# Will this change to a Trainium2 kernel pass its check?

The kernel runs 3 model parts in a row (bitnet, griffin, tinyllama) on the 8 cores of one Trainium2 chip. It is written with Tile and Bass and kept as a source tree under src/, which a build step joins into one file. The check builds it, runs it in the instruction-level simulator with the race detector on, and compares the outputs with a reference. The source before the change passes.

## The change

~~~diff
--- a/src/bitnet/layer.py
+++ b/src/bitnet/layer.py
@@ -1,5 +1,6 @@
 from src.bitnet import angles, attend, embed, ffn, qkv, wo
 from src.bitnet.config import D, SCALE
+from src.bitnet.weights import load_last_head
 from src.common.base import OP
 from src.common.consts import Consts
 from src.common.exchange import exchange
@@ -10,6 +11,7 @@
 from src.windows import AFTER_MIX, IN_BRANCHES, IN_UP, START
 def load(k):
     x, gain = embed.load_input(k)
+    k.last_head = load_last_head(k)
     k.rank = Rank(k.nc.sync)
     k.stream.window(START)
     k.rank_dve = Rank(k.nc.vector)
@@ -38,7 +40,7 @@
     w, last, chunks = k.stream, [k.tile(f"b_{n}4T") for n in "kv"], [k.tile(f"b_mix{i}") for i in range(3)]
     tables, keys, values = pair_keys_values(k, hT, rstd, table)
     rope0 = qkv.query(k, 0, hT, w["b_wq"])
-    share = qkv.project_all(k, "kv", hT, w["b_w4"], slice(0, 2 * qkv.KV_SHARE))
+    share = qkv.project_all(k, "kv", hT, k.last_head, slice(0, 2 * qkv.KV_SHARE))
     query0 = rope0.finish(tables)
     with exchange(k, last) as ex:
         qkv.send_last_head(k, ex, share, last)
--- a/src/bitnet/plan.py
+++ b/src/bitnet/plan.py
@@ -29,7 +29,7 @@
     *[(f"b_{n}_all", [P, T], F32, 1, 2) for n in ("cos", "sin")],
     *[(f"b_{n}_half", [P, HALF], F32, 1, 2) for n in ("cos", "sin")],
     *[(f"b_w{n}_0", [P, TILES, P], BF, 0, 1) for n in "kv"],
-    ("b_w4_0", [P, TILES, 2 * KV_SHARE], BF, 0, 2),
+    ("b_w4", [P, TILES, 2 * KV_SHARE], BF, 0, 2),
     *weight_plan("b_wq", TILES, OWN, 4, 0, 2),
     *weight_plan("b_wo", TILES, OWN, 4, 0, 3),
     *ROWS,
--- a/src/bitnet/weights.py
+++ b/src/bitnet/weights.py
@@ -1,14 +1,16 @@
 from src.bitnet.config import KV_SHARE, OWN_HIDDEN, REST, REST_AT, SHARED, TILES, TWO
 from src.common.base import P
-from src.common.stream import by_rows
+from src.common.kernel import Rank
+from src.common.stream import Weight, by_rows
 def rows_of(k, weight, columns):
     return k.ins[weight][:, columns].rearrange("(p k) c -> p k c", k=TILES)
 def pair_head(weight):
     return lambda k: [lambda tile: [(tile[:], rows_of(k, weight, k.rank.shared(P)))]]
-def last_head(k):
-    columns = k.rank.own(KV_SHARE, 4 * P)
-    halves = (("bitnet_w_k", 0), ("bitnet_w_v", KV_SHARE))
-    return [lambda tile: [(tile[:, :, at : at + KV_SHARE], rows_of(k, n, columns)) for n, at in halves]]
+def load_last_head(k):
+    tile, columns = k.tile("b_w4"), Rank(k.nc.scalar).own(KV_SHARE, 4 * P)
+    for n, at in (("bitnet_w_k", 0), ("bitnet_w_v", KV_SHARE)):
+        k.nc.scalar.dma_start(out=tile[:, :, at : at + KV_SHARE], in_=rows_of(k, n, columns))
+    return Weight([tile], TILES)
 def own_columns(k, w):
     return [(0, w[:, k.rank.own(TWO)]), (TWO, w[:, k.rank.shared(P, SHARED)])]
 def model_columns(weight, parts, **how):
@@ -45,7 +47,6 @@
 LOADS = [
     ("b_wk", pair_head("bitnet_w_k")),
     ("b_wv", pair_head("bitnet_w_v")),
-    ("b_w4", last_head),
     ("b_wq", model_columns("bitnet_w_q", 4, pattern="(p k) c -> p k c", k=TILES)),
     ("b_wo", model_columns("bitnet_w_o", 4)),
     ("b_wg", model_rows("bitnet_w_gate", 4)),
--- a/src/windows.py
+++ b/src/windows.py
@@ -1,7 +1,7 @@
 from src.common.base import BF, F32
 START, AFTER_MIX, IN_UP, IN_BRANCHES, IN_GATES, IN_UP2, IN_DOWN2, IN_PROJECT = range(8)
 WINDOWS = [
-    ["b_wk", "b_wv", "b_wq", "b_w4", "b_wo", "b_wg:3"],
+    ["b_wk", "b_wv", "b_wq", "b_wo", "b_wg:3"],
     ["b_wg:2", "b_wu:2"],
     ["b_wu:3", "b_wd", "g_wu", "g_wy", "g_wo", "g_wr"],
     ["g_wi", "g_wg:2"],
~~~

## Review

The diff moves the load of b_w4 from the weight stream to a direct DMA on k.nc.scalar through load_last_head. This grep starts from the names in the diff: where are b_w4, last_head, the stream's Weight class and the Rank class defined or used in src/?

~~~text
$ grep -rnE 'b_w4|last_head|Weight\(|class Rank|class Weight|Rank\(|project_all|weight_plan' src
src/griffin/plan.py:3:from src.common.stream import weight_plan
src/griffin/plan.py:7:    *weight_plan("g_wu", 16, OWN, 2, 2, 6),
src/griffin/plan.py:8:    *weight_plan("g_wy", 16, OWN, 2, 2, 6),
src/griffin/plan.py:9:    *weight_plan("g_wr", 16, OWN, 2, 3, 7),
src/griffin/plan.py:10:    *weight_plan("g_wi", 16, OWN, 2, 3, 7),
src/griffin/plan.py:11:    *weight_plan("g_wo", 16, OWN, 2, 3, 8),
src/griffin/plan.py:12:    *weight_plan("g_wg", 16, OWN_HIDDEN, 4, 4, 9),
src/griffin/plan.py:13:    *weight_plan("g_wup", 16, OWN_HIDDEN, 4, 5, 9),
src/griffin/plan.py:14:    *weight_plan("g_wd", 32, OWN, 4, 5, 10),
src/windows.py:4:    ["b_wk", "b_wv", "b_wq", "b_w4", "b_wo", "b_wg:3"],
src/common/stream.py:4:def weight_plan(name, tiles, columns, parts, born, dies):
src/common/stream.py:11:class Weight:
src/common/stream.py:31:        weight = self.done.setdefault(name, Weight([], 0))
src/common/kernel.py:2:class Rank:
src/tinyllama/plan.py:2:from src.common.stream import weight_plan
src/tinyllama/plan.py:5:    *weight_plan("t_wq", 16, 512, 2, 9, 11),
src/tinyllama/plan.py:6:    *weight_plan("t_wk", 16, 64, 1, 9, 11),
src/tinyllama/plan.py:7:    *weight_plan("t_wv", 16, 64, 1, 9, 11),
src/tinyllama/plan.py:8:    *weight_plan("t_wo", 16, OWN, 1, 10, 13),
src/bitnet/layer.py:13:    k.rank = Rank(k.nc.sync)
src/bitnet/layer.py:15:    k.rank_dve = Rank(k.nc.vector)
src/bitnet/layer.py:31:    rope = qkv.Rope(k, 0, "b_kT0", qkv.project_all(k, "kv", hT, w["b_wk"]))
src/bitnet/layer.py:32:    k.nc.scalar.copy(vT[:], qkv.project_all(k, "kv", hT, w["b_wv"]))
src/bitnet/layer.py:41:    share = qkv.project_all(k, "kv", hT, w["b_w4"], slice(0, 2 * qkv.KV_SHARE))
src/bitnet/layer.py:44:        qkv.send_last_head(k, ex, share, last)
src/bitnet/plan.py:4:from src.common.stream import weight_plan
src/bitnet/plan.py:32:    ("b_w4_0", [P, TILES, 2 * KV_SHARE], BF, 0, 2),
src/bitnet/plan.py:33:    *weight_plan("b_wq", TILES, OWN, 4, 0, 2),
src/bitnet/plan.py:34:    *weight_plan("b_wo", TILES, OWN, 4, 0, 3),
src/bitnet/weights.py:8:def last_head(k):
src/bitnet/weights.py:48:    ("b_w4", last_head),
src/bitnet/ffn.py:14:    return Weight(tiles, 4)
src/bitnet/qkv.py:7:def project_all(k, use, hT, weights, columns=slice(0, P)):
src/bitnet/qkv.py:11:def send_last_head(k, ex, ps, gathered):
src/bitnet/qkv.py:34:    return Rope(k, 2 + i, f"b_qT{i}", project_all(k, "q", hT, weights, slice(i * P, (i + 1) * P)))
~~~

The names are defined in src/common/stream.py (Weight at line 11), src/common/kernel.py (Rank at line 2) and src/bitnet/weights.py; b_w4 is read at src/bitnet/layer.py line 41. From the Weight and stream hits: how does the stream issue a load, on which engine, and what does Weight expect of its constructor and tiles?

~~~text
$ cat -n src/common/stream.py | sed -n '1,60p'
1	from src.common.base import BF, P
2	from src.common.exchange import reads_gathered
3	RING = 24
4	def weight_plan(name, tiles, columns, parts, born, dies):
5	    return [(f"{name}_{i}", [P, n, columns], BF, born, dies) for i, (_, n) in enumerate(cut(tiles, parts))]
6	def landed_plan(windows: dict):
7	    return [(f"landed{n}", [1, 8], dtype, 0, 99) for n, dtype in windows.items()]
8	def cut(tiles, parts):
9	    step = -(-tiles // parts)
10	    return [(first, min(step, tiles - first)) for first in range(0, tiles, step)]
11	class Weight:
12	    def __init__(self, tiles, step):
13	        self.tiles, self.step = tiles, step
14	    def __call__(self, tile, columns=slice(None)):
15	        return self.tiles[tile // self.step][:, tile % self.step, columns]
16	class Stream:
17	    def __init__(self, k, loads, windows):
18	        self.k, self.done, self.count = k, {}, 0
19	        self.sems = [k.tc.alloc_semaphore(f"stream{i}") for i in range(RING)]
20	        self.loads, self.windows = dict(loads), windows
21	        assert set(self.loads) == {n.partition(":")[0] for w in windows for n in w}
22	    def issue(self, tile, pairs, reads=()):
23	        k, sem = self.k, self.sems[self.count % RING]
24	        self.count += 1
25	        with k.tc.tile_critical(name=f"load{self.count}", done={(sem, 16 * len(pairs)): [t[:] for t in (tile, *reads)]}):
26	            for out, in_ in pairs:
27	                k.nc.sync.dma_start(out=out, in_=in_).then_inc(sem, 16)
28	    def load(self, item):
29	        name, _, count = item.partition(":")
30	        makers = self.loads[name](self.k)
31	        weight = self.done.setdefault(name, Weight([], 0))
32	        first = len(weight.tiles)
33	        for i in range(first, first + int(count) if count else len(makers)):
34	            tile = self.k.tile(f"{name}_{i}")
35	            self.issue(tile, makers[i](tile))
36	            weight.tiles.append(tile)
37	            weight.step = weight.tiles[0].shape[1]
38	    def window(self, n, after=None):
39	        if after is not None:
40	            tile = self.k.tile(f"landed{n}")
41	            reads_gathered(self.k, self.k.nc.sync.dma_start(out=tile[:], in_=after[0:1, 0:8]))
42	        for item in self.windows[n]:
43	            self.load(item)
44	    def __getitem__(self, name: str):
45	        return self.done[name]
46	def by_rows(pieces, parts, pattern="(k p) c -> p k c", **sizes):
47	    views = [(at, v.rearrange(pattern, **(sizes or dict(p=P))), v.shape[1]) for at, v in pieces]
48	    def part(first, n):
49	        return lambda tile: [(tile[:, :, at : at + width], v[:, first : first + n, :]) for at, v, width in views]
50	    return [part(first, n) for first, n in cut(views[0][1].shape[1], parts)]
51	def sliced(weight, parts):
52	    return lambda k: by_rows([(0, k.ins[weight][:, :])], parts)
53	def grouped(weight, group, parts):
54	    def load(k):
55	        view = k.ins[weight].rearrange("(r p i) c -> p r (i c)", p=P, i=group)
56	        ranks = view.shape[1]
57	        def part(first, n):
58	            return lambda tile: [(tile[:].rearrange("p (r i) c -> p r (i c)", i=group), view[:, first : first + n])]
59	        return [part(first, n) for first, n in cut(ranks, parts)]
60	    return load
~~~

The same grep pointed to src/common/kernel.py line 2 for class Rank, which the change now builds on k.nc.scalar. What does Rank do on its engine, and how does k.tile find a name such as b_w4?

~~~text
$ cat -n src/common/kernel.py | sed -n '1,70p'
1	from src.common.base import ds
2	class Rank:
3	    def __init__(self, engine):
4	        self.pid = engine.partition_id()
5	        self.pair = self.pid // 2
6	        self.half = self.pid % 2
7	        self.other = (self.pid + 1) % 2
8	    def own(self, width: int, base: int = 0):
9	        return ds(self.pid * width + base, width)
10	    @staticmethod
11	    def at(value, width: int):
12	        return ds(value, width)
13	    def shared(self, width: int, base: int = 0):
14	        return ds(self.pair * width + base, width)
15	class Kernel:
16	    def __init__(self, tc, ins, outs, arena):
17	        self.tc, self.nc, self.ins, self.outs, self.arena = tc, tc.nc, ins, outs, arena
18	        self.turn, self.sections, self.section_sems = 0, {}, {}
19	    def section_semaphore(self, engine):
20	        self.sections[engine] = n = self.sections.get(engine, 0) + 1
21	        key = engine, n % 2
22	        if key not in self.section_sems:
23	            self.section_sems[key] = self.tc.alloc_semaphore(f"section_{engine}{n % 2}")
24	        return self.section_sems[key]
25	    def tile(self, name):
26	        return self.arena.tile(name)
~~~

The same grep pointed to src/bitnet/layer.py lines 13, 15, 31, 32 and 41, around the last two of the diff's three hunks in that file. In which order are the embed load, the new scalar load, the Rank on sync and the first window issued, and what stands before the use of b_w4?

~~~text
$ cat -n src/bitnet/layer.py | sed -n '1,65p'
1	from src.bitnet import angles, attend, embed, ffn, qkv, wo
2	from src.bitnet.config import D, SCALE
3	from src.common.base import OP
4	from src.common.consts import Consts
5	from src.common.exchange import exchange
6	from src.common.handover import HandOver
7	from src.common.kernel import Rank
8	from src.common.norms import Rstd
9	from src.common.warm import keep_warm, prepare
10	from src.windows import AFTER_MIX, IN_BRANCHES, IN_UP, START
11	def load(k):
12	    x, gain = embed.load_input(k)
13	    k.rank = Rank(k.nc.sync)
14	    k.stream.window(START)
15	    k.rank_dve = Rank(k.nc.vector)
16	    k.consts = Consts(k)
17	    mask = attend.make_mask(k)
18	    prepare(k)
19	    table = angles.load_angles(k)
20	    angles.double(k, table)
21	    return x, gain, table, mask
22	def turned_input(k, x, gain):
23	    k.sums = k.tile("b_ss")
24	    embed.squares(k, x, 0, "act")
25	    embed.squares(k, x, 1, "dve")
26	    hT = embed.turn_input(k, x, gain)
27	    embed.squares(k, x, 2, "act")
28	    return hT, embed.norm(k)
29	def pair_keys_values(k, hT, rstd, table):
30	    w, vT = k.stream, k.tile("b_vT")
31	    rope = qkv.Rope(k, 0, "b_kT0", qkv.project_all(k, "kv", hT, w["b_wk"]))
32	    k.nc.scalar.copy(vT[:], qkv.project_all(k, "kv", hT, w["b_wv"]))
33	    k.scaled_sign = k.tile("b_scaled_sign")
34	    k.nc.vector.tensor_scalar(k.scaled_sign[:], k.consts.sign[:], SCALE**0.5, None, op0=OP.mult)
35	    tables = angles.turn_angles(k, table, embed.spread_norm(k, rstd))
36	    return tables, rope.finish(tables), qkv.turn_values(k, 0, vT, rstd)
37	def attention(k, hT, rstd, table, mask):
38	    w, last, chunks = k.stream, [k.tile(f"b_{n}4T") for n in "kv"], [k.tile(f"b_mix{i}") for i in range(3)]
39	    tables, keys, values = pair_keys_values(k, hT, rstd, table)
40	    rope0 = qkv.query(k, 0, hT, w["b_wq"])
41	    share = qkv.project_all(k, "kv", hT, w["b_w4"], slice(0, 2 * qkv.KV_SHARE))
42	    query0 = rope0.finish(tables)
43	    with exchange(k, last) as ex:
44	        qkv.send_last_head(k, ex, share, last)
45	    banks0 = attend.scores(k, 0, query0, keys)
46	    half_tables, k.mask, half = angles.half_tables(k, tables), attend.half_mask(k, mask), k.tile("b_hT_half")
47	    embed.take_half(k, half[:], hT)
48	    rows0 = attend.rows(k, 0, banks0)
49	    rope1 = qkv.query(k, 1, hT, w["b_wq"])
50	    query1 = rope1.finish(tables)
51	    turned0 = attend.turn(k, 0, rows0)
52	    rope2 = qkv.query(k, 2, half, w["b_wq"])
53	    with exchange(k, chunks) as ex:
54	        last_keys = qkv.Rope(k, 1, "b_kT1", last[0], in_psum=False).finish(tables)
55	        ex.gather(chunks[0][:], attend.mix(k, 0, turned0, values)[:])
56	        query2 = rope2.finish(half_tables)
57	        banks1 = attend.scores(k, 1, query1, keys)
58	        last_values = qkv.turn_values(k, 1, last[1], rstd)
59	        rows1 = attend.rows(k, 1, banks1)
60	        rows2 = attend.rows(k, 2, attend.scores(k, 2, query2, last_keys))
61	        ex.gather(chunks[1][:], attend.mix(k, 1, attend.turn(k, 1, rows1), values)[:])
62	        mixed = attend.mix(k, 2, attend.turn(k, 2, rows2), last_values)
63	        ex.gather(chunks[2][:].rearrange("p a (b t) -> p (a b) t", b=2), mixed[:])
64	    return chunks
65	def feed_forward(k, x1, handover, meanwhile):
~~~

src/common/stream.py lines 22-27 issued b_w4 on nc.sync inside tile_critical with a ring of 24 semaphores; kernel.py lines 3-7 read the partition on the given engine; layer.py line 12 calls embed.load_input before it. Which plain DMAs and critical sections does src/ hold, by engine?

~~~text
$ grep -rnE 'dma_start|tile_critical|then_inc|partition_id|nc\.scalar\.(wait|load|reg)|wait_ge' src
src/common/section.py:9:        self.guard = self.k.tc.tile_critical(name=self.name, done=self.done)
src/common/section.py:13:        inst.then_inc(self.sems[engine], 1)
src/common/section.py:18:            on.wait_ge(self.sems[engine], value)
src/common/outputs.py:7:                k.nc.sync.dma_start(out=out, in_=source)
src/common/stream.py:25:        with k.tc.tile_critical(name=f"load{self.count}", done={(sem, 16 * len(pairs)): [t[:] for t in (tile, *reads)]}):
src/common/stream.py:27:                k.nc.sync.dma_start(out=out, in_=in_).then_inc(sem, 16)
src/common/stream.py:41:            reads_gathered(self.k, self.k.nc.sync.dma_start(out=tile[:], in_=after[0:1, 0:8]))
src/common/kernel.py:4:        self.pid = engine.partition_id()
src/bitnet/angles.py:8:        k.nc.gpsimd.dma_start(out=tile[:, i, 0:2, 0:64], in_=a[0:256, :].rearrange("(t p) c -> p t c", p=P))
src/bitnet/angles.py:9:        k.nc.gpsimd.dma_start(out=tile[0:64, i, 2:3, 0:64], in_=a[256:320, :].rearrange("(t p) c -> p t c", p=64))
src/bitnet/embed.py:10:        k.nc.scalar.dma_start(out=tile[:n, :], in_=x[t0 : t0 + n, :])
src/bitnet/embed.py:12:    k.nc.scalar.dma_start(out=gain[:], in_=k.ins["bitnet_g_a"].rearrange("(p k) -> p k", k=TILES))
~~~

layer.py line 12 places embed.load_input directly ahead of the new load_last_head call in the diff, and kernel.py line 4 shows Rank reads partition_id on its engine. Which tiles and queues does load_input use, and does any of its work already stand on k.nc.scalar?

~~~text
$ cat -n src/bitnet/embed.py | sed -n '1,50p'
1	from src.bitnet.config import D, HALF, HALF_TOKENS, SHARED, T, TILES, TOKENS, TWO
2	from src.common.base import AF, OP, P
3	from src.common.exchange import reads_gathered
4	from src.common.norms import rstd_columns, spread
5	from src.common.transpose import evacuate, transpose
6	def load_input(k):
7	    x = k.ins["bitnet_x"]
8	    tiles = [k.tile(f"b_x{t}") for t in range(3)]
9	    for tile, (t0, n) in zip(tiles, TOKENS):
10	        k.nc.scalar.dma_start(out=tile[:n, :], in_=x[t0 : t0 + n, :])
11	    gain = k.tile("b_gain_bf")
12	    k.nc.scalar.dma_start(out=gain[:], in_=k.ins["bitnet_g_a"].rearrange("(p k) -> p k", k=TILES))
13	    return tiles, gain
14	def load_own_input(k):
15	    x, own, shared = k.ins["bitnet_x"], k.tile("b_xown"), k.tile("b_xshared")
16	    columns = k.rank.own(TWO)
17	    two = x[0:256, columns].rearrange("(t p) c -> p t c", p=P)
18	    k.stream.issue(own, [(own[:, 0:2, :], two), (own[0:64, 2, :], x[256:320, columns])])
19	    half = k.rank.half * HALF
20	    pairs = [(shared[:n, t, :], x[k.rank.at(half + t0, n), k.rank.shared(P, SHARED)]) for t, (t0, n) in enumerate(HALF_TOKENS)]
21	    k.stream.issue(shared, pairs)
22	    return own, shared
23	def turn_input(k, tiles, gain_bf):
24	    nc = k.nc
25	    out, gain = k.tile("b_hT"), k.tile("b_gain")
26	    nc.vector.tensor_copy(gain[:], gain_bf[:])
27	    strided = [x[:, :].rearrange("t (p k) -> t p k", k=TILES) for x in tiles]
28	    banks = [k.arena.half("turn")[:, 0 : 3 * T].rearrange("p (j t) -> p j t", j=3) for _ in range(7)]
29	    for t, (t0, n) in enumerate(TOKENS):
30	        for b, bank in enumerate(banks):
31	            tiles_of_bank = range(3 * b, min(3 * b + 3, TILES))
32	            for j in tiles_of_bank:
33	                transpose(k, bank[:, j % 3, t0 : t0 + n], strided[t][:n, :, j])
34	            if t == 2:
35	                for j in tiles_of_bank:
36	                    evacuate(k, out[:, j, :], bank[:, j % 3, :], gain[:, j : j + 1], engine=("dve", "act")[b % 2])
37	    return out
38	def squares(k, tiles, t, engine):
39	    n, junk, total = TOKENS[t][1], k.tile(f"b_junk{t}"), k.sums
40	    x = tiles[t][:n, :]
41	    if engine == "dve":
42	        k.nc.vector.scalar_tensor_tensor(junk[:n, :], x, 1.0, x, op0=OP.mult, op1=OP.mult, accum_out=total[:n, t : t + 1])
43	    else:
44	        k.nc.scalar.activation(junk[:n, :], x, AF.Square, accum_out=total[:n, t : t + 1])
45	def norm(k):
46	    out = k.tile("b_rstd")
47	    rstd_columns(k, out[:, 0:2], k.sums[:, 0:2], D)
48	    rstd_columns(k, out[0:64, 2:3], k.sums[0:64, 2:3], D)
49	    return out
50	def spread_norm(k, rstd):
~~~

layer.py line 41 passes the weight to qkv.project_all, which the first grep placed at src/bitnet/qkv.py line 7. How does project_all call the Weight, and does it hold the reads in a critical section that would need its own wait for b_w4?

~~~text
$ cat -n src/bitnet/qkv.py | sed -n '1,40p'
1	from src.bitnet.config import KV_SHARE, T, TILES, TOKENS
2	from src.common.base import P
3	from src.common.exchange import GATHER_ROWS
4	from src.common.linear import project
5	from src.common.rope import rotate, swap
6	from src.common.transpose import evacuate, transpose
7	def project_all(k, use, hT, weights, columns=slice(0, P)):
8	    ps = k.arena.bank(use)[: columns.stop - columns.start, 0 : hT.shape[2]]
9	    project(k, ps, weights, columns, [(j, hT[:, j, :]) for j in range(TILES)])
10	    return ps
11	def send_last_head(k, ex, ps, gathered):
12	    mine = k.tile("b_kv4_mine")
13	    evacuate(k, mine[:], ps, engine="act")
14	    for i, out in enumerate(gathered):
15	        ex.gather(out[:], mine[i * KV_SHARE : (i + 1) * KV_SHARE, :], GATHER_ROWS)
16	def turn_values(k, i, vT, rstd):
17	    out, ps = k.tile(f"b_v{i}"), k.arena.half("vt")
18	    for t, (t0, n) in enumerate(TOKENS):
19	        transpose(k, ps[:n, t * P : (t + 1) * P], vT[:, t0 : t0 + n])
20	    for t, (t0, n) in enumerate(TOKENS):
21	        evacuate(k, out[:n, t, :], ps[:n, t * P : (t + 1) * P], rstd[:n, t : t + 1], engine=("dve", "act", "dve")[t])
22	    return out
23	def scratch(k, i, width=T):
24	    return [k.tile(f"b_rope_{n}{i}")[:, 0:width] for n in ("sw", "a", "b")]
25	class Rope:
26	    def __init__(self, k, n, name, heads, in_psum=True):
27	        self.k, self.name, self.heads, self.scratch = k, name, heads, scratch(k, n, heads.shape[1])
28	        swap(k, self.scratch[0], heads, in_psum)
29	    def finish(self, tables):
30	        out = self.k.tile(self.name)
31	        rotate(self.k, out[:], self.heads, tables, self.scratch)
32	        return out
33	def query(k, i, hT, weights):
34	    return Rope(k, 2 + i, f"b_qT{i}", project_all(k, "q", hT, weights, slice(i * P, (i + 1) * P)))
~~~

embed.py lines 9-12 issue four plain DMAs on nc.scalar before the new load; qkv.py line 9 hands the weight to project from src.common.linear. Hazards: unordered matmul reads, stream ring shift, SBUF placement. Is the weight read inside a guarded section, and what waits for its tiles?

~~~text
$ cat -n src/common/linear.py | sed -n '1,45p'
1	from src.common.exchange import reads_gathered
2	class Output:
3	    def __init__(self, view, weights, columns, fresh=True):
4	        self.view, self.weights, self.columns, self.started = view, weights, columns, not fresh
5	        self.shared = view.shape[-1] * 2 <= 512
6	    def add(self, k, sources, last, in_section=False):
7	        for n, (tile, moving) in enumerate(sources):
8	            stop = last and n == len(sources) - 1
9	            weights = self.weights(tile, self.columns)[: moving.shape[0]]
10	            inst = k.nc.tensor.matmul(self.view, weights, moving, start=not self.started, stop=stop, skip_group_check=self.shared)
11	            if not in_section:
12	                reads_gathered(k, inst)
13	            self.started = True
14	        return inst
15	def project(k, view, weights, columns, sources):
16	    Output(view, weights, columns).add(k, sources, True)
17	def waves(k, outputs, chunks, early, done):
18	    for sources in chunks[:early]:
19	        for out in outputs:
20	            out.add(k, sources, False)
21	    rest = [s for sources in chunks[early:] for s in sources]
22	    for i, out in enumerate(outputs):
23	        out.add(k, rest, True)
24	        done(i)
~~~

stream.py line 25 gives tile_critical a done map of a ring semaphore and 16 per pair, and taking b_w4 out shifts every later load by one ring slot. Where does the library define tile_critical?

~~~text
$ grep -rnE 'tile_critical|\bdone\b|def alloc_semaphore|sem_clear|dma_sem|DMA.*lane|def partition_id' lib/concourse
(library or docs, not printed)
~~~

The plan line in the diff keeps shape and lifetime 0 to 2 but renames the tile to b_w4. Where does src/ build the arena that k.tile asks, and does placement use the plan's order, names or lifetimes, so that bytes could move?

~~~text
$ grep -rnE 'class Arena|born|dies|sort|offset|def tile|PLAN' src
src/main.py:4:def tile_stack_bitnet_griffin_tinyllama_kernel(tc, ins: dict, outs: list) -> None:
src/griffin/plan.py:6:PLAN = [
src/schedule.py:5:from src.bitnet.plan import PLAN as BITNET
src/schedule.py:15:from src.griffin.plan import PLAN as GRIFFIN
src/schedule.py:20:from src.tinyllama.plan import PLAN as TINYLLAMA
src/schedule.py:22:PLAN = [*consts.PLAN, *warm.PLAN, *landed_plan(LANDED), *vectors.plan(VECTOR_ROWS), *BITNET, *GRIFFIN, *TINYLLAMA]
src/schedule.py:46:        k = Kernel(tc, ins, outs, Arena(sbuf, psum, PLAN, BANKS))
src/common/warm.py:4:PLAN = [("warm_zeros", [P, WIDTH], BF, 0, 99)]
src/common/section.py:28:            for (engine, value), tiles in sorted(self.tiles.items()):
src/common/arena.py:5:    def __init__(self, name, shape, dtype, born, dies):
src/common/arena.py:6:        self.name, self.shape, self.dtype, self.born, self.dies = name, list(shape), dtype, born, dies
src/common/arena.py:11:        self.offset = None
src/common/arena.py:14:    for e in sorted(entries, key=lambda e: (-e.size, e.born, e.name)):
src/common/arena.py:16:        for other in sorted((o for o in done if o.born <= e.dies and e.born <= o.dies), key=lambda o: o.offset):
src/common/arena.py:17:            if other.offset - spot >= e.size:
src/common/arena.py:19:            spot = max(spot, other.offset + other.size)
src/common/arena.py:20:        e.offset = spot
src/common/arena.py:25:class Arena:
src/common/arena.py:31:    def tile(self, name: str):
src/common/arena.py:33:        return self.sbuf.tile(e.shape, e.dtype, name=name, tag=name, offset=e.offset)
src/common/arena.py:38:        return self.psum.tile(shape, dtype, name=f"{name}_{n}", tag=f"{name}_{bank}", offset=bank * BANK_BYTES)
src/common/arena.py:42:    return [sum(e.size for e in entries if e.born <= s <= e.dies) for s in range(14)]
src/common/stream.py:4:def weight_plan(name, tiles, columns, parts, born, dies):
src/common/stream.py:5:    return [(f"{name}_{i}", [P, n, columns], BF, born, dies) for i, (_, n) in enumerate(cut(tiles, parts))]
src/common/consts.py:3:PLAN = [
src/common/norms.py:50:def rstd_plan(prefix, tokens, born, dies):
src/common/norms.py:52:        (prefix + "_cols", [P, 3], F32, born, born),
src/common/norms.py:53:        (prefix + "_diag", [P, tokens], F32, born, born),
src/common/norms.py:54:        (prefix + "_r", [P, tokens], F32, born, dies),
src/common/kernel.py:25:    def tile(self, name):
src/tinyllama/plan.py:4:PLAN = [
src/build.py:89:            self.edits.append((n.lineno, n.col_offset, n.end_col_offset, new))
src/build.py:95:                self.edit(n.lineno, n.col_offset, n.id, new)
src/build.py:103:                        self.edits.append((a.lineno, a.col_offset, a.end_col_offset, f"{a.name} as {self.prefix}{short}"))
src/build.py:105:                        self.edits.append((a.lineno, a.col_offset, a.end_col_offset, f"{a.name}, {short} as {self.prefix}{short}"))
src/build.py:108:            self.edits.append((n.lineno, n.col_offset, n.end_col_offset, "global " + ", ".join(self.prefix + x for x in n.names)))
src/build.py:112:            self.edit(n.lineno, line.index(n.name.encode(), line.index(b"class " if isinstance(n, ast.ClassDef) else b"def ", n.col_offset) + 4), n.name, self.prefix + n.name)
src/build.py:147:        for line, col, old, new in sorted(set(self.edits), reverse=True):
src/build.py:184:        for x in (*m.imports, *sorted(m.strong)):
src/bitnet/result.py:18:def tiles(k):
(41 lines in all)
~~~

arena.py line 14 sorts on size, born and name and embeds no plan order; linear.py lines 10-12 pass every project matmul to reads_gathered; the library defines tile_critical at tile_rust.pyi line 849. What does reads_gathered do to a matmul's waits?

~~~text
$ cat -n src/common/exchange.py | sed -n '1,70p'
1	from contextlib import contextmanager
2	from concourse.replica_groups import get_cc_xor_peer_info
3	from concourse import mybir
4	from src.common.base import GROUP, RANKS
5	GATHER = "R p c -> S p R c"
6	GATHER_TOKENS = "R p t c -> S p t R c"
7	GATHER_ROWS = "R p c -> S (R p) c"
8	SENDS = "sends"
9	class Exchange:
10	    def __init__(self, k, cc):
11	        self.k, self.cc, self.used = k, cc, 0
12	    def _next(self):
13	        self.used += 1
14	        return self.cc.sems[self.used - 1]
15	    def gather(self, dst, src, pattern=GATHER, **sizes):
16	        sem = self._next()
17	        inc = self.cc.remote_dma_broadcast_einops(dst, src, remote_sem=sem, repeat=pattern, sizes=sizes or None)
18	        self.k.tc.add_to_no_dep_group(SENDS, self.cc.last_trigger.ins)
19	        self.cc.wait_inc(sem, inc, acquire=[dst])
20	    def to_first(self, whole, pairs):
21	        sem, pool = self._next(), [mybir.EngineType.Pool]
22	        for arm in self.k.tc.SwitchCoreId(pool):
23	            rank = arm.logical % RANKS
24	            if rank:
25	                to = get_cc_xor_peer_info(arm.logical, rank, node_id_4=arm.node_id_4)
26	                for slot, source in pairs:
27	                    self.cc.remote_dma(
28	                        slot(rank),
29	                        source,
30	                        remote_sem=sem,
31	                        pid=to.peer_pid,
32	                        routing_id=to.peer_routing_id,
33	                        dma_engine_mask=to.peer_dma_mask,
34	                    )
35	            else:
36	                self.cc.wait_entry_barrier(synchronizes=[whole])
37	                peers = (get_cc_xor_peer_info(arm.logical + r, r, node_id_4=arm.node_id_4) for r in range(1, RANKS))
38	                engines = sum(bin(peer.peer_dma_mask).count("1") for peer in peers)
39	                self.cc.wait_inc(sem, engines * len(pairs), acquire=[whole])
40	def reads_gathered(k, inst):
41	    k.tc.declare_no_dep(inst.ins, group=SENDS, reason="the arrivals cover the data")
42	    return inst
43	@contextmanager
44	def exchange(k, outs, gathers=None, stream=None):
45	    with k.tc.collective(replica_groups=GROUP, shared_outs=[o[:] for o in outs], sems=gathers or len(outs), stream=stream) as cc:
46	        yield Exchange(k, cc)
~~~

exchange.py lines 40-42 declare no dependency of a matmul on the SENDS group, which remote triggers join at line 18, so the b_w4 DMAs are outside it. Open: register offsets in a DMA outside tile_critical, and ring-semaphore reuse. What does tile_rust.pyi, found earlier at line 849, say on registers, DMAs and semaphore reuse?

~~~text
$ grep -rnE '[Rr]egister|dma_start|DMA (wait|sem|queue)|HWDGE|done=|reus|fresh|clears?\b' lib/concourse/tile_rust.pyi
(library or docs, not printed)
~~~

The last result showed, among other lines, a register-sourced hints option, an alloc_semaphore signature with a fresh flag, and pool reuse waits. It did not show how a register offset in a plain DMA is ordered or when a ring semaphore is reset, so both stay open.

## Verdict

1. The change takes b_w4 out of the sync stream and loads it with two plain DMAs on nc.scalar, after the four DMAs of embed.py lines 9-12.
2. Before, stream.py lines 25-27 put both DMAs in a tile_critical whose done map named the tile at 32. Now no explicit semaphore remains; Tile's own tracking likely orders the matmul after both DMAs.
3. Lost wait: linear.py lines 10-12 call reads_gathered, but exchange.py line 41 drops dependencies on group SENDS, which line 18 fills with triggers. The new DMAs are not placed in that group, so the matmul likely keeps its wait.
4. Memory: shape, birth 0 and death 2 are unchanged. arena.py line 14 sorts by size, birth and name; a shift of bytes from the shorter name is unlikely, and placement still separates overlapping lifetimes by lines 16-20.
5. Indexing: Weight([tile], TILES) gives tile // TILES = 0 and the same slice, as stream.py lines 14-15 show; line 37 gave the same step. LOADS and WINDOWS both lose the name, so line 21 holds. The columns use the same own(KV_SHARE, 4 * P).
6. Open: the ring of 24 shifts by one for later loads, and reset of a ring semaphore was not read. Open: a register offset from Rank on scalar outside tile_critical was not read. Both weigh as lesser risks; the heaviest, step 3, likely comes out safe.

Forecast: passes.

## The check

~~~text
tile_stack_bitnet_griffin_tinyllama.py: 50 modules, 1777 lines
Relative error of output 0 in the simulator: 5.014e-03
Relative error of output 1 in the simulator: 6.482e-03
Relative error of output 2 in the simulator: 6.556e-03
1 passed
~~~

## What the pass rests on

The run showed that the changed kernel passes, with relative errors at most 6.556e-03; it does not show why. exchange.py lines 18 and 41 name add_to_no_dep_group and declare_no_dep, which could remove the matmul's wait for the b_w4 DMAs. Where are they defined and documented in the library?

~~~text
$ grep -rnE 'def add_to_no_dep_group|def declare_no_dep|no_dep_group|declare_no_dep' lib/concourse
(library or docs, not printed)
~~~

The diff placed load_last_head in src/bitnet/weights.py, and the verdict run left src/ holding the changed kernel. What exactly do the lines of the loop with the two scalar DMAs and the imports read, so that an edit can take away one order only?

~~~text
$ cat -n src/bitnet/weights.py | sed -n '1,16p'
1	from src.bitnet.config import KV_SHARE, OWN_HIDDEN, REST, REST_AT, SHARED, TILES, TWO
2	from src.common.base import P
3	from src.common.kernel import Rank
4	from src.common.stream import Weight, by_rows
5	def rows_of(k, weight, columns):
6	    return k.ins[weight][:, columns].rearrange("(p k) c -> p k c", k=TILES)
7	def pair_head(weight):
8	    return lambda k: [lambda tile: [(tile[:], rows_of(k, weight, k.rank.shared(P)))]]
9	def load_last_head(k):
10	    tile, columns = k.tile("b_w4"), Rank(k.nc.scalar).own(KV_SHARE, 4 * P)
11	    for n, at in (("bitnet_w_k", 0), ("bitnet_w_v", KV_SHARE)):
12	        k.nc.scalar.dma_start(out=tile[:, :, at : at + KV_SHARE], in_=rows_of(k, n, columns))
13	    return Weight([tile], TILES)
14	def own_columns(k, w):
15	    return [(0, w[:, k.rank.own(TWO)]), (TWO, w[:, k.rank.shared(P, SHARED)])]
16	def model_columns(weight, parts, **how):
~~~

The grep pointed to tile_rust.pyi lines 703, 707 and 717 for both methods, and weights.py lines 11-12 show two DMAs with no explicit semaphore. What do the comments around lines 695-735 say a group does to a dependency, and does it cover a matmul's read of DMA-written data?

~~~text
$ cat -n lib/concourse/tile_rust.pyi | sed -n '668,747p'
(library or docs, not printed)
~~~

The stub lines showed a group form of declare_no_dep and nothing on which dependencies its default query covers. exchange.py line 8 gives the group the string sends, and linear.py line 12 passes each project matmul to reads_gathered, which declares no dependency of it on that group. Does placing the two b_w4 DMAs in that group take away the order that the change relies on?

The old stream told Tile of b_w4 through a done map; the changed load has no semaphore of its own, so its safety rests on Tile's dependency from the plain scalar DMAs at weights.py line 12 to the matmuls at linear.py line 10. Those matmuls ignore dependencies on the group sends, and the DMAs are outside it. With both DMAs in that group, the matmuls should read b_w4 with nothing ordering them after its writes, so a data race on b_w4 is likely.

~~~diff
--- a/src/bitnet/weights.py
+++ b/src/bitnet/weights.py
@@ -9,7 +9,8 @@
 def load_last_head(k):
     tile, columns = k.tile("b_w4"), Rank(k.nc.scalar).own(KV_SHARE, 4 * P)
     for n, at in (("bitnet_w_k", 0), ("bitnet_w_v", KV_SHARE)):
-        k.nc.scalar.dma_start(out=tile[:, :, at : at + KV_SHARE], in_=rows_of(k, n, columns))
+        inst = k.nc.scalar.dma_start(out=tile[:, :, at : at + KV_SHARE], in_=rows_of(k, n, columns))
+        k.tc.add_to_no_dep_group("sends", inst.ins)
     return Weight([tile], TILES)
 def own_columns(k, w):
     return [(0, w[:, k.rank.own(TWO)]), (TWO, w[:, k.rank.shared(P, SHARED)])]
~~~

The build should succeed, and the simulator should stop with the race detector's RaceCondition on b_w4, between a DMA write on the scalar queue and a matmul read on the tensor engine; an uninitialized read is the likely alternative.

~~~text
tile_stack_bitnet_griffin_tinyllama.py: 50 modules, 1778 lines
E   concourse.bass_interp.WorkerRaceCondition: Worker process crashed during simulation: 1 (exit code 1), 2 (exit code 1), 3 (exit code 1), 4 (exit code 1), 5 (exit code 1), 6 (exit code 1), 7 (exit code 1), 8 (exit code 1)
E   Worker 1 raised bass_rust.RaceCondition: Single-core race (core 0)
E   READ(b_w4_110) without proper synchronization with prior op WRITE(b_w4_110) that updates DMAHW4_88 to 16, but this READ only waited on DMAHW4_88 >= 0. The prior op is SDMA packets on HWDGE queue of Activation (qActDynamicHW) engines 0,1,2,3,4,5,6,7,8,9,10,11,12,13,14,15 (#4 on engine 0).
E   Prior Instruction I-113 : ACT DMACopy out=[dt.bfloat16@b_w4_110_set:[[640, 128], [32, 20], [1, 16]], R64[Activation_bcreg0_lo:Activation_bcreg0_hi]] in=[dt.bfloat16@bitnet_w_k_set:R[Activation_tmp_20288][[640, 2560], [1, 1], [1, 16]], R64[Activation_bcreg0_lo:Activation_bcreg0_hi]] queue=qActDynamicHW mode=Copy oob_is_err=True cce_op=AluOpType.bypass single_packet=False ant_dge_precooked=False  update:S[DMAHW4_88]+=16 layer=timed_kernel
E   Current Instruction I-7752 :  PE Ldweights in=[dt.bfloat16@b_w4_110_set:[[640, 128], [1, 32]]] tile_size=(128, 32) tile_position=(0, 0)  layer=timed_kernel
E   Prior WRITE AP: PhysicalAccessPattern(ap=[[640, 128], [32, 20], [1, 16]], offset=0, dtype=dt.bfloat16, dynamic_ap_info=None, memref='b_w4_110', memsetref='b_w4_110_set', shape_register=None, bass_ap=None)
E   Current READ AP: PhysicalAccessPattern(ap=[[640, 128], [1, 32]], offset=0, dtype=dt.bfloat16, dynamic_ap_info=None, memref='b_w4_110', memsetref='b_w4_110_set', shape_register=None, bass_ap=None)
E   Shadow view of prior WRITE:32
E   Shadow view of current READ:340
E   Prior Instruction Traceback:
E     File "test_sim_stack_bitnet_griffin_tinyllama.py", line 1161, in test_tile_stack_bitnet_griffin_tinyllama
E       _rtest()
E     File "test_sim_stack_bitnet_griffin_tinyllama.py", line 867, in test_tile_stack_bitnet_griffin_tinyllama
E       _ret = tile_stack_bitnet_griffin_tinyllama_kernel(tc, ins, outs)
E     File "src/main.py:5, in tile_stack_bitnet_griffin_tinyllama_kernel
E       schedule__run(tc, ins, outs)
E     File "src/schedule.py:49, in schedule__run
E       schedule__layers(k)
E     File "src/schedule.py:32, in schedule__layers
E       y0, handover = bitnet_layer__run(k, after_keys, before_up)
E     File "src/bitnet/layer.py:88, in bitnet_layer__run
E       x, gain, table, mask = bitnet_layer__load(k)
E     File "src/bitnet/layer.py:14, in bitnet_layer__load
E       k.last_head = bitnet_weights__load_last_head(k)
E     File "src/bitnet/weights.py:12, in bitnet_weights__load_last_head
E       inst = k.nc.scalar.dma_start(out=tile[:, :, at : at + bitnet_config__KV_SHARE], in_=bitnet_weights__rows_of(k, n, columns))
E   Current Instruction Traceback:
E     File "test_sim_stack_bitnet_griffin_tinyllama.py", line 1161, in test_tile_stack_bitnet_griffin_tinyllama
E       _rtest()
E     File "test_sim_stack_bitnet_griffin_tinyllama.py", line 867, in test_tile_stack_bitnet_griffin_tinyllama
E       _ret = tile_stack_bitnet_griffin_tinyllama_kernel(tc, ins, outs)
E     File "src/main.py:5, in tile_stack_bitnet_griffin_tinyllama_kernel
E       schedule__run(tc, ins, outs)
E     File "src/schedule.py:49, in schedule__run
E       schedule__layers(k)
E     File "src/schedule.py:32, in schedule__layers
E       y0, handover = bitnet_layer__run(k, after_keys, before_up)
E     File "src/bitnet/layer.py:92, in bitnet_layer__run
E       chunks = bitnet_layer__attention(k, hT, rstd, table, mask)
E     File "src/bitnet/layer.py:43, in bitnet_layer__attention
...
E     File "src/common/linear.py:10, in add
E       inst = k.nc.tensor.matmul(self.view, weights, moving, start=not self.started, stop=stop, skip_group_check=self.shared)
E   caused by RuntimeError: in instruction I-7752: OpDebugInfo(OpDebugInfoData { op_name: None, tensorizer_id: None, filename: Some("tile_stack_bitnet_griffin_tinyllama.py"), lineno: Some(894), bass_funcname: Some("common_linear__Output.add"), kernel_name: Some("test_tile_stack_bitnet_griffin_tinyllama:timed_kernel"), 
E   (The other workers' errors are in this exception's `raised`, and on stderr.)
1 failed
~~~

## Why

The changed kernel passes. In src/bitnet/weights.py load_last_head issues two DMAs into b_w4 on nc.scalar without a then_inc, and the matmuls of src/common/linear.py line 10 read that tile. By src/common/exchange.py line 41 they declare no dependency on the group "sends", to which the change does not add the DMAs. With both added, the run failed with RaceCondition: an Ldweights of b_w4 waited only on DMAHW4_88 >= 0, while the bitnet_w_k write raises it to 16. So the order rested on a dependency that the declaration removed once the DMAs were members. The runs do not isolate the shifted semaphore ring or the register offsets.

Here the read of b_w4 raced when its plain DMAs joined the group its matmuls ignore, and held when its load, by stream or plain DMAs, stayed outside.

Read before the verdict: src/common/stream.py:1-60, src/common/kernel.py:1-70, src/bitnet/layer.py:1-65, src/bitnet/embed.py:1-50, src/bitnet/qkv.py:1-40, src/common/linear.py:1-45, src/common/exchange.py:1-70.
